# Will this change to a Trainium2 kernel pass its check?

The kernel runs 3 model parts in a row (ditl, santa, persimmon) on the 8 cores of one Trainium2 chip. It is written with Tile and Bass and kept as a source tree under src/, which a build step joins into one file. The check builds it, runs it in the instruction-level simulator with the race detector on, and compares the outputs with a reference. The source before the change passes.

## The change

~~~diff
--- a/src/ditl/layer.py
+++ b/src/ditl/layer.py
@@ -37,7 +37,6 @@
         env.stream.hold()
         weights.k(env, (1,))
         weights.v(env)
-        weights.mod(env, 1)
         mod.columns(env, m, 0, 1)
         ln.scale_first(env, m, turned)
         consts.build_sums(env)
@@ -52,9 +51,8 @@
                     exchange.scatter(cc, 2, dst[rows, h], own[rows], "R p S t -> S p R t", wait=last, acquire=dst[:])
         qkv.values(env, m)
         exchange.scatter(cc, 3, m.v[:, :, :, 0:64], m.vo[:].rearrange("p s (h f) -> p s h f", h=2), "R p S h f -> S p R h f", acquire=m.v[:])
-        mod.compute(env, m, 1, 1)
-        exchange.gather(cc, 4, m.z1[:], m.part1[:], "R i f -> S R (i f)")
         env.stream.hold()
+        weights.mod(env, 1)
         weights.out(env)
         weights.up(env, range(0, 8))
         mod.load_gates(env, m)
@@ -62,10 +60,11 @@
         attention.run(env, m)
         for g, mix in enumerate((m.mix0, m.mix1)):
             exchange.scatter(cc, 5, m.mixes[:, :, g, :], mix[:], "R p (S i) -> S p R i", wait=g == 1, acquire=m.mixes[:])
-        warm.up(env, 6, 7)
+        mod.compute(env, m, 1, 1)
+        exchange.gather(cc, 4, m.z1[:], m.part1[:], "R i f -> S R (i f)")
+        warm.up(env, 14, 7)
         mod.columns(env, m, 1, 1)
         mod.gate(env, m, 0, 0)
-        warm.up(env, 4, 7)
 def feed_forward_half(env, load_next):
     m = env.ditl
     out.run(env, m)
~~~

## Review

The change moves weights.mod, mod.compute and exchange.gather later in src/ditl/layer.py and alters the warm.up calls. What does the layer file do before the change: which steps stand around the moved lines, and in what order?

~~~text
$ cat -n src/ditl/layer.py | sed -n '1,80p'
1	from src.common import columns, consts, exchange, tokens, warm
2	from src.common.types import ACT, ALL
3	from src.ditl import attention, ffn, ln, mod, out, plan, qkv, weights
4	from src.santa import weights as santa_weights
5	def start(env):
6	    nc, m = env.nc, env.ditl
7	    nc.scalar.preload_act_table(ACT.Tanh)
8	    weights.mod(env, 0)
9	    mod.load(env, m)
10	    for i, (p, n, rows) in enumerate(tokens.own_rows(env.ins["ditl_x"], env.pid)):
11	        (nc.sync, nc.scalar)[i % 2].dma_start(out=m.x[p : p + n, :], in_=rows)
12	    weights.q(env)
13	    weights.k(env, (0,))
14	def vectors(env):
15	    pack = columns.Pack(env.ditl.rows)
16	    for name in ("b_mod", "b_q", "b_k", "b_up"):
17	        pack.load(env.nc.gpsimd, name, env.ins["ditl_" + name])
18	    qkv.load(env, env.ditl)
19	    return pack
20	def attention_half(env):
21	    nc, tc = env.nc, env.tc
22	    m = env.ditl = env.arena.table("a", plan.TABLE)
23	    nc.vector.memset(m.v[:], 1.0)
24	    landing = [m.z0[:], m.z1[:], m.q[0:64, 0], m.q[64:128, 1], m.k[0:64, 0], m.k[64:128, 1], m.v[:, :, :, 0:64], m.mixes[:]]
25	    with tc.collective(replica_groups=ALL, shared_outs=landing, sems=6) as cc:
26	        start(env)
27	        c = consts.build(env)
28	        pack = vectors(env)
29	        mod.silu(env, m)
30	        mod.compute(env, m, 0, 1)
31	        exchange.gather(cc, 0, m.z0[:], m.part0[:], "R i f -> S R (i f)")
32	        turned = ln.first(env, m)
33	        consts.build_rest(env)
34	        pack.turn(nc, env.arena.bank(7), c.ident)
35	        pack.out(nc, m.bmod[:], "b_mod", "b_up")
36	        qkv.prepare(env, m)
37	        env.stream.hold()
38	        weights.k(env, (1,))
39	        weights.v(env)
40	        weights.mod(env, 1)
41	        mod.columns(env, m, 0, 1)
42	        ln.scale_first(env, m, turned)
43	        consts.build_sums(env)
44	        warm.up(env, 5, 7)
45	        for i, (name, own, dst) in enumerate((("q", m.qo, m.q), ("k", m.ko, m.k))):
46	            qkv.turned(env, m, name, own, 48 + 8 * i, i)
47	            for h in range(2):
48	                rows, last = slice(64 * h, 64 * h + 64), h == 1
49	                if i == 0:
50	                    exchange.scatter(cc, 1, dst[rows, h], own[rows].rearrange("p s (g i) -> p s g i", g=2), "R p S g i -> S p g R i", wait=last, acquire=dst[:])
51	                else:
52	                    exchange.scatter(cc, 2, dst[rows, h], own[rows], "R p S t -> S p R t", wait=last, acquire=dst[:])
53	        qkv.values(env, m)
54	        exchange.scatter(cc, 3, m.v[:, :, :, 0:64], m.vo[:].rearrange("p s (h f) -> p s h f", h=2), "R p S h f -> S p R h f", acquire=m.v[:])
55	        mod.compute(env, m, 1, 1)
56	        exchange.gather(cc, 4, m.z1[:], m.part1[:], "R i f -> S R (i f)")
57	        env.stream.hold()
58	        weights.out(env)
59	        weights.up(env, range(0, 8))
60	        mod.load_gates(env, m)
61	        warm.up(env, 8, 7)
62	        attention.run(env, m)
63	        for g, mix in enumerate((m.mix0, m.mix1)):
64	            exchange.scatter(cc, 5, m.mixes[:, :, g, :], mix[:], "R p (S i) -> S p R i", wait=g == 1, acquire=m.mixes[:])
65	        warm.up(env, 6, 7)
66	        mod.columns(env, m, 1, 1)
67	        mod.gate(env, m, 0, 0)
68	        warm.up(env, 4, 7)
69	def feed_forward_half(env, load_next):
70	    m = env.ditl
71	    out.run(env, m)
72	    mod.gate(env, m, 1, 0)
73	    warm.up(env, 5, 7)
74	    out.norm_second(env, m)
75	    env.stream.hold()
76	    santa_weights.projections(env)
77	    weights.down(env, range(0, 2))
78	    load_next(env)
79	    ffn.up(env, m)
80	    weights.down(env, range(2, 8))
~~~

The layer file runs mod.compute(1) and gather 4 before attention.run, and columns and gate after scatter 5. What does src/ditl/mod.py do: which tiles, banks and engines do compute, columns, load_gates and gate use?

~~~text
$ cat -n src/ditl/mod.py | sed -n '1,80p'
1	from src.common.section import section
2	from src.common.types import ACT, ADD, MUL
3	from src.ditl import config as cfg
4	TILES = (16, 32)
5	def load(env, m):
6	    env.nc.scalar.dma_start(out=m.cond[:], in_=env.ins["ditl_cond"][:, :])
7	def load_gates(env, m):
8	    for g, first in enumerate((cfg.GATE1, cfg.GATE2)):
9	        env.nc.sync.dma_start(out=m.bgate[:, g, :], in_=env.ins["ditl_b_mod"][first : first + 1024].unsqueeze(0))
10	def silu(env, m):
11	    nc, c, ps = env.nc, env.consts, env.arena.bank(1)[:, 0:1]
12	    nc.scalar.activation(m.th[:], m.cond[:], ACT.Tanh, scale=0.5)
13	    nc.vector.tensor_scalar(out=m.th[:], in0=m.th[:], scalar1=1.0, scalar2=0.5, op0=ADD, op1=MUL)
14	    nc.vector.tensor_tensor(out=m.srow[:], in0=m.th[:], in1=m.cond[:], op=MUL)
15	    nc.tensor.matmul(ps, m.srow[:], c.ones[0:1, 0:1], start=True, stop=True)
16	    nc.vector.tensor_copy(m.sc[:], ps)
17	def compute(env, m, part, which):
18	    nc, c, n, w = env.nc, env.consts, TILES[part], env.stream.get(f"a_mod{part}")
19	    ps, t, rows = env.arena.bank(0), env.arena.bank(1), (m.part0, m.part1)[part]
20	    with section(env, f"a_mod{part}", which) as s:
21	        for i in range(n):
22	            last = nc.tensor.matmul(ps[:, i : i + 1], w[:, i * 128 : (i + 1) * 128], m.sc[:], start=True, stop=True)
23	        nc.vector.wait_ge(s.pe.sem, s.pe.up(last))
24	        nc.tensor.wait_ge(s.dve.sem, s.dve.up(nc.vector.tensor_copy(m.own[:, 0:n], ps[:, 0:n])))
25	        k = s.pe.up(nc.tensor.transpose(t[0:n, 0:128], m.own[:, 0:n], c.ident32[:]))
26	        nc.vector.wait_ge(s.pe.sem, k)
27	        s.dve.up(nc.vector.tensor_copy(rows[:], t[0:n, 0:128]))
28	        s.free(s.pe, w, m.sc, m.own, c.ident32, *env.arena.banks(0))
29	        s.free(s.dve, m.own, rows, *env.arena.banks(0))
30	def columns(env, m, part, which):
31	    nc, c, n, z = env.nc, env.consts, TILES[part], (m.z0, m.z1)[part]
32	    ps, first = env.arena.bank(0), 16 * part
33	    with section(env, f"a_columns{part}", which) as s:
34	        for i in range(n):
35	            last = nc.tensor.matmul(ps[:, i : i + 1], z[:, i * 128 : (i + 1) * 128], c.ones[0:8, 0:1], start=True, stop=True)
36	        if part == 0:
37	            env.stream.go(nc.tensor)
38	        nc.vector.wait_ge(s.pe.sem, s.pe.up(last))
39	        k = s.dve.up(nc.vector.tensor_tensor(out=m.cols[:, first : first + n], in0=ps[:, 0:n], in1=m.bmod[:, first : first + n], op=ADD))
40	        nc.vector.wait_ge(s.dve.sem, k)
41	        scale = m.cols[:, (cfg.C_SCALE1, cfg.C_SCALE2)[part] :][:, 0:8]
42	        s.dve.up(nc.vector.tensor_scalar_add(scale, scale, 1.0))
43	        s.free(s.pe, z, c.ones, *env.arena.banks(0))
44	        s.free(s.dve, m.cols, m.bmod, *env.arena.banks(0))
45	def gate(env, m, g, which):
46	    nc, c, a, first = env.nc, env.consts, env.arena, (cfg.GATE1, cfg.GATE2)[g] - 2048
47	    out = (m.gate0, m.gate1)[g]
48	    with section(env, f"a_gate{g}", which) as s:
49	        for half in range(2):
50	            bank, cols = a.bank(4 + half), slice(first + half * 512, first + half * 512 + 512)
51	            nc.tensor.matmul(bank, c.ones[0:8, :], m.z1[:, cols], start=True, stop=False)
52	            n = s.pe.up(nc.tensor.matmul(bank, c.ones[0:1, :], m.bgate[:, g, half * 512 : (half + 1) * 512], start=False, stop=True))
53	            nc.scalar.wait_ge(s.pe.sem, n)
54	            s.act.up(nc.scalar.copy(out[:, half * 512 : (half + 1) * 512], bank))
55	        s.free(s.pe, m.z1, m.bgate, c.ones, *a.banks(4, 5))
56	        s.free(s.act, out, *a.banks(4, 5))
~~~

mod.compute works in banks 0 and 1, and mod.columns releases a hold on the stream with stream.go for part 0. Where in src/ are hold, go and get of the stream defined and called?

~~~text
$ grep -rnE 'stream\.|def (hold|go|get|put|load|take)|class Stream' src
src/ditl/layer.py:37:        env.stream.hold()
src/ditl/layer.py:57:        env.stream.hold()
src/ditl/layer.py:75:    env.stream.hold()
src/ditl/mod.py:5:def load(env, m):
src/ditl/mod.py:7:def load_gates(env, m):
src/ditl/mod.py:18:    nc, c, n, w = env.nc, env.consts, TILES[part], env.stream.get(f"a_mod{part}")
src/ditl/mod.py:37:            env.stream.go(nc.tensor)
src/ditl/attention.py:15:                env.stream.go(nc.tensor)
src/ditl/weights.py:4:    env.stream.load(f"a_mod{part}", [128, cols.stop - cols.start], lambda t: [(t[:], env.ins["ditl_w_mod"][:, cols])], slot=part)
src/ditl/weights.py:7:        env.stream.load(f"a_{name}{j}", [128, 4, 1024], lambda t, j=j: [(t[:], tiled(env.ins[f"ditl_w_{name}"], 4 * j, 4))], slot=slots[j])
src/ditl/weights.py:19:        env.stream.load(f"a_up{j}", [128, 8, 512], lambda t, part=part: [(t[:], tiled(env.ins["ditl_w_up"], 0, 8, part))], slot=(10, 11, 0, 1, 2, 3, 4, 5)[j])
src/ditl/ffn.py:11:            ps, w = a.bank(4 + j % 4), env.stream.get(f"a_up{j}")
src/ditl/ffn.py:32:            w = env.stream.get(f"a_down{k // 4}")
src/ditl/qkv.py:4:def load(env, m):
src/ditl/qkv.py:14:    ws = [env.stream.get(f"a_{name}{j}") for j in range(2)]
src/ditl/qkv.py:37:    ws = [env.stream.get(f"a_v{j}") for j in range(2)]
src/ditl/out.py:15:    ws = [env.stream.get(f"a_o{j}") for j in range(2)]
src/ditl/out.py:24:                env.stream.go(nc.tensor)
src/common/bias.py:1:def load(eng, rows, vectors):
src/common/stream.py:6:class Stream:
src/common/stream.py:12:    def hold(self):
src/common/stream.py:20:    def go(self, engine):
src/common/stream.py:23:    def load(self, name, shape, srcs, slot):
src/common/stream.py:36:    def get(self, name):
src/common/columns.py:5:    def load(self, eng, name, vector):
src/santa/layer.py:7:def load(env):
src/santa/layer.py:27:        env.stream.hold()
src/santa/layer.py:32:        env.stream.hold()
src/santa/layer.py:65:    stream.hold()
src/santa/layer.py:71:            stream.pause()
src/santa/layer.py:77:            stream.pause()
src/santa/layer.py:88:        stream.pause()
src/santa/layer.py:93:        stream.pause()
src/santa/layer.py:98:        stream.pause()
src/santa/layer.py:100:        stream.pause()
src/santa/layer.py:105:        stream.pause()
src/santa/layer.py:109:        stream.pause()
src/santa/layer.py:115:        stream.pause()
src/santa/layer.py:121:        stream.pause()
src/santa/fold.py:5:def load(env, m):
(70 lines in all)
~~~

The layer file calls weights.mod, weights.k, weights.v, weights.out and weights.up, and the change moves weights.mod behind the second hold. What does src/ditl/weights.py do for each: which slot and which size?

~~~text
$ cat -n src/ditl/weights.py | sed -n '1,60p'
1	from src.common.weights import tiled
2	def mod(env, part):
3	    cols = (slice(0, 2048), slice(2048, 6144))[part]
4	    env.stream.load(f"a_mod{part}", [128, cols.stop - cols.start], lambda t: [(t[:], env.ins["ditl_w_mod"][:, cols])], slot=part)
5	def rows(env, name, slots, js=None):
6	    for j in js if js is not None else range(len(slots)):
7	        env.stream.load(f"a_{name}{j}", [128, 4, 1024], lambda t, j=j: [(t[:], tiled(env.ins[f"ditl_w_{name}"], 4 * j, 4))], slot=slots[j])
8	def q(env, js=None):
9	    rows(env, "q", (2, 3), js)
10	def k(env, js=None):
11	    rows(env, "k", (4, 5), js)
12	def v(env):
13	    rows(env, "v", (6, 7))
14	def out(env):
15	    rows(env, "o", (8, 9))
16	def up(env, js):
17	    for j in js:
18	        part = (512 * j, 512 * j + 512)
19	        env.stream.load(f"a_up{j}", [128, 8, 512], lambda t, part=part: [(t[:], tiled(env.ins["ditl_w_up"], 0, 8, part))], slot=(10, 11, 0, 1, 2, 3, 4, 5)[j])
20	def down(env, js):
21	    rows(env, "down", (6, 7, 10, 11, 0, 1, 2, 3), js)
~~~

The grep located Stream in src/common/stream.py, and weights.py puts a_mod1 in slot 1 and also a_up3 in slot 1; weights.up now stands before mod.compute(1), the reader of a_mod1. Another hazard so far: the hold that mod1 now waits behind. How do load, get, hold and go treat a slot that is loaded again?

~~~text
$ cat -n src/common/stream.py | sed -n '1,60p'
1	from src.common.types import BF16, KB
2	SLOT = 8 * KB
3	SLOTS = 12
4	RING = 104 * KB
5	CACHE = 80 * KB
6	class Stream:
7	    def __init__(self, env):
8	        self.env, self.loads = env, {}
9	        self.sems = [env.tc.alloc_semaphore(f"slot{i}") for i in range(SLOTS + 3)]
10	        self.gate, self.held, self.opened, self.passed = env.tc.alloc_semaphore("gate"), 0, 0, 0
11	        self.paused = env.tc.alloc_semaphore("paused")
12	    def hold(self):
13	        self.held += 1
14	    def pause(self):
15	        self.held += 1
16	        self.passed = self.held
17	        with self.env.tc.tile_critical(name="pause", done={(self.paused, 1): []}):
18	            self.env.nc.sync.wait_ge(self.gate, self.held)
19	            self.env.nc.sync.nop().then_inc(self.paused, 1)
20	    def go(self, engine):
21	        self.opened += 1
22	        engine.nop().then_inc(self.gate, 1)
23	    def load(self, name, shape, srcs, slot):
24	        at = RING + slot * SLOT if slot < SLOTS else CACHE + (slot - SLOTS) * SLOT
25	        t = self.env.arena.place(f"w_{name}", shape, BF16, at)
26	        parts, done, sem = srcs(t), {}, self.sems[slot]
27	        with self.env.tc.tile_critical(name=f"load_{name}", done=done):
28	            if self.passed < self.held:
29	                self.passed = self.held
30	                self.env.nc.sync.wait_ge(self.gate, self.held)
31	            for view, src in parts:
32	                self.env.nc.sync.dma_start(out=view, in_=src).then_inc(sem, 16)
33	            done[(sem, 16 * len(parts))] = [t[:]]
34	        self.loads[name] = t
35	        return t
36	    def get(self, name):
37	        return self.loads[name]
~~~

stream.py line 24 sets a place from the slot number, line 25 calls arena.place and line 37 returns the stored tile unchecked. So a_up3 takes the bytes of a_mod1, both in slot 1, before mod.compute(1). How do arena.place and the bank functions treat overlapping tiles?

~~~text
$ cat -n src/common/arena.py | sed -n '1,28p'
1	from src.common.types import F32, KB, P
2	SLAB = 207 * KB
3	BANK = 512
4	class Arena:
5	    def __init__(self, nc, stack):
6	        self.nc = nc
7	        self.base = -(-nc.sbuf_base // 32) * 32
8	        self.slab = stack.enter_context(nc.sbuf_tensor("slab", [P, SLAB // 4], F32))
9	        assert nc.sbuf_base == self.base + SLAB
10	        pairs = [nc.alloc_psum_tensor(f"pair{i}", [P, 2, BANK], F32) for i in range(2)]
11	        self.psum = [pairs[0], pairs[0], pairs[1], pairs[1], *(nc.alloc_psum_tensor(f"bank{i}", [P, 1, BANK], F32) for i in range(4, 8))]
12	    def place(self, name, shape, dtype, at):
13	        size = 4 if dtype == F32 else 2
14	        for d in shape[1:]:
15	            size *= d
16	        assert at % 32 == 0 and at + size <= SLAB, (name, at, size)
17	        return self.nc.alloc_sbuf_tensor_at(name, list(shape), dtype, offset=self.base + at)
18	    def table(self, layer, rows):
19	        out = Table()
20	        for name, (shape, dtype, at) in rows.items():
21	            setattr(out, name, self.place(f"{layer}_{name}", shape, dtype, at))
22	        return out
23	    def bank(self, i, n=1):
24	        return self.psum[i][:, :, :] if n == 2 else self.psum[i][:, i % 2 if i < 4 else 0, :]
25	    def banks(self, *which):
26	        return list({id(self.psum[i]): self.psum[i] for i in which}.values())
27	class Table:
28	    pass
~~~

stream.py shows holds as a counter awaited on the sync queue. mod.compute takes its weight tile from the stream, and attention.run releases the second hold at line 15 of its file, per the grep. Where does the release stand, and which banks and tiles does attention.run use and wait on?

~~~text
$ cat -n src/ditl/attention.py | sed -n '1,58p'
1	from src.ditl.pipeline import Pipeline, Unit
2	from src.common.section import section
3	from src.common.types import AX, BF16, MUL
4	from src.ditl import config as cfg
5	def unit(env, m, g, h):
6	    nc, c, index = env.nc, env.consts, 2 * g + h
7	    lo, free = 64 * h, 64 - 64 * h
8	    queries = m.q[:, h, g].rearrange("p r i -> p (r i)")
9	    keys = m.k[:, h].rearrange("p r t -> p (r t)")
10	    def score(i):
11	        def f(pair, b):
12	            q = queries[:, i * 128 : (i + 1) * 128]
13	            last = nc.tensor.matmul(pair[:, b, :], q, keys[:, b * 512 : (b + 1) * 512], start=True, stop=True)
14	            if index + i + b == 0:
15	                env.stream.go(nc.tensor)
16	            return last
17	        return f
18	    def maxima(i):
19	        return lambda pair: (pair.rearrange("p b f -> p (b f)"), m.mw[:, index, free + i : free + i + 1])
20	    def key(j):
21	        def f(bank):
22	            last = nc.tensor.matmul(bank, keys[:, j * 128 : (j + 1) * 128], queries, start=True, stop=True)
23	            return last, bank, m.pt[:, index % 2, j, :]
24	        return f
25	    def turn(t):
26	        return nc.tensor.transpose(t, m.mw[:, index, :], c.ident[:])
27	    def shift(t):
28	        out = queries[free : free + 64].rearrange("p (b f) -> p b f", b=4)
29	        src = t[free : free + 64].unsqueeze(1).broadcast_to([64, 4, 128])
30	        return nc.vector.tensor_tensor(out=out, in0=src, in1=c.blocks[free : free + 64], op=MUL)
31	    def weigh(j, bank):
32	        for i in range(4):
33	            last = nc.tensor.matmul(bank[:, 65 * i : 65 * i + 65], m.pt[:, index % 2, j, i * 128 : (i + 1) * 128], m.v[:, j, h, :],
34	                                    start=j == 0 and i == 0, stop=j == 7, skip_group_check=True)
35	        return last
36	    def norm(s, bank):
37	        out = bank[:, 0:260].rearrange("p (t f) -> p t f", t=4)
38	        rec = m.rec[:, index, :]
39	        n = s.dve.up(nc.vector.reciprocal(rec, out[:, :, 64]))
40	        nc.vector.wait_ge(s.dve.sem, n)
41	        s.dve.up(nc.vector.tensor_tensor(out=m.mixq[:, 4 * g : 4 * g + 4, lo : lo + 64], in0=out[:, :, 0:64],
42	                                         in1=rec.unsqueeze(2).broadcast_to([128, 4, 64]), op=MUL))
43	    def after(s, bank, n):
44	        t, mix = bank.bitcast(BF16)[:, 0:512], (m.mix0, m.mix1)[g]
45	        nc.tensor.wait_ge(s.dve.sem, n)
46	        for i in range(4):
47	            last = nc.tensor.transpose(t[:, i * 128 : (i + 1) * 128], m.mixq[:, 4 * g + i, :], c.ident[:])
48	        nc.scalar.wait_ge(s.pe.sem, s.pe.up(last))
49	        s.act.up(nc.scalar.copy(mix[:], t))
50	        s.free(s.act, mix)
51	    return Unit([score(i) for i in range(4)], [maxima(i) for i in range(4)], turn, shift, [key(j) for j in range(8)], weigh, norm, after if h else None)
52	def run(env, m):
53	    c = env.consts
54	    with section(env, "a_attention") as s:
55	        Pipeline(env, s, cfg.SCALE).run([unit(env, m, g, h) for g in range(2) for h in range(2)])
56	        s.free(s.pe, m.q, m.k, m.v, m.pt, m.mw, m.mixq, c.ident, *env.arena.banks(*range(8)))
57	        s.free(s.dve, m.q, m.mw, m.rec, m.mixq, c.blocks, *env.arena.banks(*range(8)))
58	        s.free(s.act, m.pt, *env.arena.banks(*range(8)))
~~~

arena.place puts tiles at given addresses with no test of overlap, and uses alloc_sbuf_tensor_at. Open: a_up3 is loaded into slot 1 before a_mod1 is read. Does the docs folder say how such tensors, and overlapping ones, are tracked?

~~~text
$ grep -rnE 'sbuf_tensor_at|alloc_sbuf_tensor|raw tensor|nc\.sbuf_tensor|another tensor|other tensor'"'"'s|same bytes|last use' docs/trainium-docs/programming-models
(library or docs, not printed)
~~~

The docs grep pointed to 02-tile.md line 154 on alloc_sbuf_tensor_at tensors of different names on shared bytes, which are treated as aliases. How does Tile order accesses to such aliases at the edge of a critical section, in traced order or by a kept lifetime?

~~~text
$ cat -n docs/trainium-docs/programming-models/02-tile.md | sed -n '136,190p'
(library or docs, not printed)
~~~

attention.py line 15 releases the gate with the first score matmul, and the pipeline file runs the units. Open is whether the load of a_mod1, which now waits for that gate, can block the attention: where do the pipeline's engines wait, and on what?

~~~text
$ cat -n src/ditl/pipeline.py | sed -n '1,70p'
1	from src.common.types import ACT, AX, BF16, MAX
2	TURNED = slice(448, 512)
3	class Unit:
4	    def __init__(self, scores, maxima, turn, shift, keys, weigh, norm, after=None):
5	        self.scores, self.maxima, self.turn, self.shift = scores, maxima, turn, shift
6	        self.keys, self.weigh, self.norm, self.after = keys, weigh, norm, after
7	class Pipeline:
8	    def __init__(self, env, s, scale):
9	        self.env, self.nc, self.s, self.scale = env, env.nc, s, scale
10	        self.read, self.freed = [0, 0], [0, 0]
11	        self.tiles = self.copied = 0
12	        self.late = None
13	    def out(self, k):
14	        return self.env.arena.bank(6 + k % 2)
15	    def score(self, units, k, step):
16	        if k >= len(units):
17	            return
18	        nc, s, unit, i = self.nc, self.s, units[k], step // 2
19	        pair = self.env.arena.bank(2 * (i % 2), 2)
20	        if step % 2 == 0:
21	            nc.tensor.wait_ge(s.dve.sem, self.read[i % 2])
22	        last = unit.scores[i](pair, step % 2)
23	        if step % 2:
24	            nc.vector.wait_ge(s.pe.sem, s.pe.up(last))
25	            src, dst = unit.maxima[i](pair)
26	            self.read[i % 2] = self.maxed = s.dve.up(nc.vector.tensor_reduce(out=dst, in_=src, axis=AX, op=MAX, negate=True))
27	    def turn(self, unit, k):
28	        nc, s, t = self.nc, self.s, self.out(k)[:, TURNED].bitcast(BF16)
29	        nc.tensor.wait_ge(s.dve.sem, self.maxed)
30	        nc.tensor.wait_ge(s.act.sem, self.copied)
31	        nc.vector.wait_ge(s.pe.sem, s.pe.up(unit.turn(t)))
32	        self.ready = s.dve.up(unit.shift(t))
33	    def weigh(self, units, k, j, n):
34	        nc, s, unit = self.nc, self.s, units[k]
35	        nc.tensor.wait_ge(s.act.sem, n)
36	        last = unit.weigh(j, self.out(k))
37	        if j == 7:
38	            nc.vector.wait_ge(s.pe.sem, s.pe.up(last))
39	            unit.norm(s, self.out(k))
40	            self.late = (unit, self.out(k), s.dve.n) if unit.after else None
41	    def run(self, units):
42	        nc, s = self.nc, self.s
43	        for step in range(8):
44	            self.score(units, 0, step)
45	        self.turn(units[0], 0)
46	        for step in range(2):
47	            self.score(units, 1, step)
48	        before = None
49	        for k, unit in enumerate(units):
50	            nc.tensor.wait_ge(s.dve.sem, self.ready)
51	            for j in range(8):
52	                b = self.tiles % 2
53	                self.tiles += 1
54	                nc.tensor.wait_ge(s.act.sem, self.freed[b])
55	                last, src, dst = unit.keys[j](self.env.arena.bank(4 + b))
56	                nc.scalar.wait_ge(s.pe.sem, s.pe.up(last))
57	                self.freed[b] = s.act.up(nc.scalar.activation(dst, src, ACT.Exp, scale=self.scale))
58	                if j == 7 and k + 1 < len(units):
59	                    self.turn(units[k + 1], k + 1)
60	                self.score(units, k + 1 + (j > 5), (j + 2) % 8)
61	                if before:
62	                    self.weigh(units, *before)
63	                before = (k, j, self.freed[b])
64	                if j == 2 and self.late:
65	                    late, bank, count = self.late
66	                    late.after(s, bank, count)
67	                    self.late, self.copied = None, s.act.n
68	        self.weigh(units, *before)
69	        late, bank, count = self.late
70	        late.after(s, bank, count)
~~~

The pipeline's engines wait on the section's own counts, as printed. By 02-tile.md line 154, for critical sections with done=, tensors that alloc_sbuf_tensor_at placed on shared bytes under different names are aliases, save one whose SBTensorHandle the kernel builds itself; outside such a section's body and at its edges, Tile treats their accesses as if they overlapped within a single tensor. So the load of a_up3 into slot 1, traced first, likely comes before mod.compute(1) reads a_mod1. The remaining question is how the simulator reports a read of bytes that another tensor has written since. Which lines of its source concern uninitialised or foreign reads by tensor?

~~~text
$ grep -rnE 'shadow.init|shadow_init|[Uu]ninitiali|init_shadow|memory_owner|tensor_id' lib/concourse
(library or docs, not printed)
~~~

The check option check_uninitialized_reads is on by default at bass_interp_rust.pyi line 453. Do lines of bass_interp_rust.pyi name a read that is checked per tensor?

~~~text
$ grep -rnE 'uninit|Uninit|tensor name|owner|overlap|initialized' lib/concourse/bass_interp_rust.pyi
(library or docs, not printed)
~~~

The stub lines name check_uninitialized_reads and mark_initialized_by_host, which takes a memory reference by name, so a check per tensor is likely, but the lines do not show its rule. Slot 1 is overwritten by a_up3 before mod.compute(1) reads a_mod1. Does the check report this as a bad read, or only as wrong outputs?

## Verdict

1. The change puts the load of a_mod1 behind the second hold, ahead of weights.out and weights.up, and mod.compute(1) with gather 4 behind attention and scatter 5.
2. ditl/weights.py line 4 gives a_mod1 slot 1; line 19 gives a_up3 slot 1 as well. stream.py line 24 makes one address of both, and arena.py line 17 places them there under two names.
3. Before, layer.py line 55 read a_mod1 ahead of line 59, so the load of a_up3 followed that read. Now a_up3 is traced first. At the edges of the critical sections Tile treats accesses to such aliases as if they overlapped within a single tensor, so the likely order is: a_mod1 load, a_up3 load, then the matmuls of mod.py line 22. No wait restores the lost bytes, and stream.get (line 37) returns the old tile unchecked. This weighs most: the matmuls read a tensor whose 8 KB now belong to a_up3. The simulator likely stops there as a bad read; its rule was not seen, so wrong values remains open.
4. Deadlock: the hold is released by the first score matmul (attention.py line 15), which stands ahead of mod.compute(1); the waits in pipeline.py are on the section's own counts. A block is unlikely.

Forecast: bad read.

## The check

~~~text
tile_stack_ditl_santa_persimmon.py: 50 modules, 1711 lines
E   concourse.bass_interp.WorkerFailure: Worker process crashed during simulation: 1 (exit code 1), 2 (exit code 1), 3 (exit code 1), 4 (exit code 1), 5 (exit code 1), 6 (exit code 1), 7 (exit code 1), 8 (exit code 1)
E   Worker 1 raised RuntimeError: Attempt to read data for sbuf tensor timed_kernel/w_a_mod1_536 (id: 67) accessed memory that's potentially conflicting with
E     - timed_kernel/w_a_up3_567 (debug: Some(OpDebugInfo(OpDebugInfoData { op_name: None, tensorizer_id: None, filename: Some("tile_stack_ditl_santa_persimmon.py"), lineno: Some(35), bass_funcname: Some("common_arena__Arena.place"), kernel_name: Some("test_tile_stack_ditl_santa_persimmon:timed_kernel"), 
E    [len(self.mem_ids) = 194]
E   caused by RuntimeError: in instruction I-1039: OpDebugInfo(OpDebugInfoData { op_name: None, tensorizer_id: None, filename: Some("tile_stack_ditl_santa_persimmon.py"), lineno: Some(592), bass_funcname: Some("ditl_mod__compute"), kernel_name: Some("test_tile_stack_ditl_santa_persimmon:timed_kernel"), 
E   (The other workers' errors are in this exception's `raised`, and on stderr.)
1 failed
~~~

## Finding the cause

The check stopped at the read of a_mod1 after a_up3, in mod.compute, as a bad read. A candidate cure is to give a_mod1 a slot that is idle until after mod.compute(1), such as slot 6 of a_v0. Does qkv.values free its a_v tiles?

~~~text
$ cat -n src/ditl/qkv.py | sed -n '1,49p'
1	from src.common import bias
2	from src.common.section import section
3	from src.common.types import ACT, ADD
4	def load(env, m):
5	    bias.load(env.nc.gpsimd, m.brow, [env.ins[name][:] for name in ("ditl_b_v", "ditl_b_o", "ditl_b_down")])
6	def prepare(env, m):
7	    nc = env.nc
8	    for h, lo in ((0, 64), (1, 0)):
9	        nc.vector.memset(m.q[lo : lo + 64, h], 0.0)
10	        nc.vector.memset(m.k[lo : lo + 64, h], 1.0)
11	    nc.vector.memset(m.mw[:], 0.0)
12	def turned(env, m, name, out, first, which):
13	    nc, a = env.nc, env.arena
14	    ws = [env.stream.get(f"a_{name}{j}") for j in range(2)]
15	    banks = (0, 1) if name == "q" else (4, 5)
16	    with section(env, f"a_{name}", which) as s:
17	        for half, b in enumerate(banks):
18	            ps = a.bank(b)
19	            for i in range(4):
20	                for k in range(8):
21	                    w = ws[k // 4][:, k % 4, (4 * half + i) * 128 : (4 * half + i + 1) * 128]
22	                    last = nc.tensor.matmul(ps[:, i * 128 : (i + 1) * 128], w, m.h[:, k, :], start=k == 0, stop=k == 7)
23	            n, pairs = s.pe.up(last), slice(4 * half, 4 * half + 4)
24	            col = m.bmod[:, first + 4 * half : first + 4 * half + 4]
25	            if half == 0:
26	                nc.vector.wait_ge(s.pe.sem, n)
27	                s.dve.up(nc.vector.tensor_tensor(out=out[:, pairs, :], in0=ps.rearrange("p (s t) -> p s t", s=4), in1=col.unsqueeze(2).broadcast_to([128, 4, 128]), op=ADD))
28	            else:
29	                nc.scalar.wait_ge(s.pe.sem, n)
30	                for i in range(4):
31	                    s.act.up(nc.scalar.activation(out[:, 4 + i, :], ps[:, i * 128 : (i + 1) * 128], ACT.Identity, bias=col[:, i : i + 1]))
32	        s.free(s.pe, m.h, *ws, *a.banks(*banks))
33	        s.free(s.dve, out, m.bmod, *a.banks(banks[0]))
34	        s.free(s.act, out, m.bmod, *a.banks(banks[1]))
35	def values(env, m):
36	    nc, a, c = env.nc, env.arena, env.consts
37	    ws = [env.stream.get(f"a_v{j}") for j in range(2)]
38	    with section(env, "a_v") as s:
39	        for half in range(2):
40	            ps, cols = a.bank(6 + half), slice(512 * half, 512 * half + 512)
41	            bias.start(nc, ps, c.ones, m.brow, 0, cols)
42	            for k in range(8):
43	                last = nc.tensor.matmul(ps, m.h[:, k, :], ws[k // 4][:, k % 4, cols], start=False, stop=k == 7)
44	            eng, up, copy = ((nc.vector, s.dve, nc.vector.tensor_copy), (nc.scalar, s.act, nc.scalar.copy))[half]
45	            eng.wait_ge(s.pe.sem, s.pe.up(last))
46	            up.up(copy(m.vo[:, 4 * half : 4 * half + 4, :].rearrange("p s f -> p (s f)"), ps))
47	        s.free(s.pe, m.h, m.brow, c.ones, *ws, *a.banks(6, 7))
48	        s.free(s.dve, m.vo, *a.banks(6))
49	        s.free(s.act, m.vo, *a.banks(7))
~~~

Slots 6 and 7 serve a_v0, a_v1, a_down0 and a_down1 by the lines of src/ditl/weights.py. Which further loads in src/ name a slot, and at what point could one of them take slot 6?

~~~text
$ grep -rnE 'slot|SLOT' src
src/ditl/layer.py:81:def finish(env, cc, slot):
src/ditl/layer.py:83:    exchange.gather(cc, slot, env.y0_all[:, :, :], m.y[:], "R p f -> S R p f")
src/ditl/weights.py:4:    env.stream.load(f"a_mod{part}", [128, cols.stop - cols.start], lambda t: [(t[:], env.ins["ditl_w_mod"][:, cols])], slot=part)
src/ditl/weights.py:5:def rows(env, name, slots, js=None):
src/ditl/weights.py:6:    for j in js if js is not None else range(len(slots)):
src/ditl/weights.py:7:        env.stream.load(f"a_{name}{j}", [128, 4, 1024], lambda t, j=j: [(t[:], tiled(env.ins[f"ditl_w_{name}"], 4 * j, 4))], slot=slots[j])
src/ditl/weights.py:19:        env.stream.load(f"a_up{j}", [128, 8, 512], lambda t, part=part: [(t[:], tiled(env.ins["ditl_w_up"], 0, 8, part))], slot=(10, 11, 0, 1, 2, 3, 4, 5)[j])
src/common/stream.py:2:SLOT = 8 * KB
src/common/stream.py:3:SLOTS = 12
src/common/stream.py:9:        self.sems = [env.tc.alloc_semaphore(f"slot{i}") for i in range(SLOTS + 3)]
src/common/stream.py:23:    def load(self, name, shape, srcs, slot):
src/common/stream.py:24:        at = RING + slot * SLOT if slot < SLOTS else CACHE + (slot - SLOTS) * SLOT
src/common/stream.py:26:        parts, done, sem = srcs(t), {}, self.sems[slot]
src/common/exchange.py:4:def _land(cc, slot, inc, wait, acquire, sources=()):
src/common/exchange.py:5:    key = (id(cc), slot)
src/common/exchange.py:8:        cc.wait_inc(cc.sems[slot], Due.total.pop(key), acquire=[acquire], acquire_for_writing=list(sources))
src/common/exchange.py:9:def gather(cc, slot, dst, src, pattern, wait=True, acquire=None):
src/common/exchange.py:10:    inc = cc.remote_dma_broadcast_einops(dst, src, remote_sem=cc.sems[slot], repeat=pattern)
src/common/exchange.py:11:    _land(cc, slot, inc, wait, dst if acquire is None else acquire)
src/common/exchange.py:12:def scatter(cc, slot, dst, src, pattern, wait=True, acquire=None, **sizes):
src/common/exchange.py:13:    inc = cc.remote_dma_broadcast_einops(dst, src, remote_sem=cc.sems[slot], rearrange=pattern, sizes=sizes or None)
src/common/exchange.py:14:    _land(cc, slot, inc, wait, dst if acquire is None else acquire)
src/common/exchange.py:15:def reduce(cc, slot, dst, src, pattern, **sizes):
src/common/exchange.py:16:    inc = cc.remote_dma_broadcast_einops(dst, src, remote_sem=cc.sems[slot], reduce=pattern, op=ADD, sizes=sizes or None)
src/common/exchange.py:17:    _land(cc, slot, inc, True, dst, [src])
src/santa/layer.py:52:def down(env, cc, slot, g, nb):
src/santa/layer.py:55:    exchange.scatter(cc, slot, getattr(m, f"z{nb}")[:], part[:], "R (S i) t f -> S (R i) t f", i=16)
src/santa/layer.py:56:def add_up(env, cc, slot, g, nb, which):
src/santa/layer.py:59:    exchange.gather(cc, slot, env.y1[g][nb], y, "R p f -> S R p f")
src/santa/weights.py:4:    load("b_kv", [128, 2, 2, 8, 128], lambda t: [(t[:, i], ins[n].rearrange("(h p k) c -> p h k c", **shape)) for i, n in enumerate(("santa_w_k", "santa_w_v"))], slot=8)
src/santa/weights.py:5:    load("b_q", [128, 2, 8, 256], lambda t: [(t[:], ins["santa_w_q"].rearrange("(h p k) c -> p h k c", **shape))], slot=9)
src/santa/weights.py:8:        env.stream.load(f"b_o{j}", [128, 2, 2048], lambda t, j=j: [(t[:], tiled(env.ins["santa_w_o"], 2 * j, 2))], slot=4 + j)
src/santa/weights.py:11:        env.stream.load(f"b_up{j}", [128, 4, 1024], lambda t, j=j: [(t[:], tiled(env.ins["santa_w_up"], 4 * j, 4))], slot=j)
src/santa/weights.py:14:        env.stream.load(f"b_down{j}", [128, 2, 2048], lambda t, j=j: [(t[:], tiled(env.ins["santa_w_down"], 2 * j, 2))], slot=4 + j)
src/persimmon/layer.py:19:def share(env, cc, slot):
src/persimmon/layer.py:20:    exchange.gather(cc, slot, env.persimmon.hs[:], env.persimmon.h[:], "R p k t -> S p R k t")
src/persimmon/layer.py:34:def mix(env, cc, slot):
src/persimmon/layer.py:35:    exchange.gather(cc, slot, env.persimmon.mixes[:], env.persimmon.mix[:], "R p k t -> S p R k t")
src/persimmon/layer.py:36:def output(env, cc, slot):
src/persimmon/layer.py:39:    exchange.gather(cc, slot, m.ys[:], m.y[:], "R p f -> S p R f")
(44 lines in all)
~~~

The printed output names worker 1, tensor w_a_mod1 and tensor w_a_up3. Do the other workers' errors in check.log name w_a_mod1 as well?

~~~text
$ grep -rnE 'Attempt to read|RuntimeError|conflicting|Race|[Dd]eadlock' check.log
17:RuntimeError: in instruction I-1039: OpDebugInfo(OpDebugInfoData { op_name: None, tensorizer_id: None, filename: Some("tile_stack_ditl_santa_persimmon.py"), lineno: Some(592), bass_funcname: Some("ditl_mod__compute"), kernel_name: Some("test_tile_stack_ditl_santa_persimmon:timed_ke
33:RuntimeError: Attempt to read data for sbuf tensor timed_kernel/w_a_mod1_536 (id: 67) accessed memory that's potentially conflicting with
37:RuntimeError: in instruction I-1039: OpDebugInfo(OpDebugInfoData { op_name: None, tensorizer_id: None, filename: Some("tile_stack_ditl_santa_persimmon.py"), lineno: Some(592), bass_funcname: Some("ditl_mod__compute"), kernel_name: Some("test_tile_stack_ditl_santa_persimmon:timed_ke
53:RuntimeError: Attempt to read data for sbuf tensor timed_kernel/w_a_mod1_536 (id: 67) accessed memory that's potentially conflicting with
57:RuntimeError: in instruction I-1039: OpDebugInfo(OpDebugInfoData { op_name: None, tensorizer_id: None, filename: Some("tile_stack_ditl_santa_persimmon.py"), lineno: Some(592), bass_funcname: Some("ditl_mod__compute"), kernel_name: Some("test_tile_stack_ditl_santa_persimmon:timed_ke
73:RuntimeError: Attempt to read data for sbuf tensor timed_kernel/w_a_mod1_536 (id: 67) accessed memory that's potentially conflicting with
77:RuntimeError: in instruction I-1039: OpDebugInfo(OpDebugInfoData { op_name: None, tensorizer_id: None, filename: Some("tile_stack_ditl_santa_persimmon.py"), lineno: Some(592), bass_funcname: Some("ditl_mod__compute"), kernel_name: Some("test_tile_stack_ditl_santa_persimmon:timed_ke
93:RuntimeError: Attempt to read data for sbuf tensor timed_kernel/w_a_mod1_536 (id: 67) accessed memory that's potentially conflicting with
97:RuntimeError: in instruction I-1039: OpDebugInfo(OpDebugInfoData { op_name: None, tensorizer_id: None, filename: Some("tile_stack_ditl_santa_persimmon.py"), lineno: Some(592), bass_funcname: Some("ditl_mod__compute"), kernel_name: Some("test_tile_stack_ditl_santa_persimmon:timed_ke
113:RuntimeError: Attempt to read data for sbuf tensor timed_kernel/w_a_mod1_536 (id: 67) accessed memory that's potentially conflicting with
117:RuntimeError: in instruction I-1039: OpDebugInfo(OpDebugInfoData { op_name: None, tensorizer_id: None, filename: Some("tile_stack_ditl_santa_persimmon.py"), lineno: Some(592), bass_funcname: Some("ditl_mod__compute"), kernel_name: Some("test_tile_stack_ditl_santa_persimmon:timed_k
133:RuntimeError: Attempt to read data for sbuf tensor timed_kernel/w_a_mod1_536 (id: 67) accessed memory that's potentially conflicting with
[cut]
~~~

layer.py line 75 calls the santa projections before weights.down, after mod.compute(1) in traced order. Which slots do the loads of src/santa/weights.py take?

~~~text
$ cat -n src/santa/weights.py | sed -n '1,14p'
1	from src.common.weights import tiled
2	def projections(env):
3	    ins, load, shape = env.ins, env.stream.load, dict(p=128, k=8)
4	    load("b_kv", [128, 2, 2, 8, 128], lambda t: [(t[:, i], ins[n].rearrange("(h p k) c -> p h k c", **shape)) for i, n in enumerate(("santa_w_k", "santa_w_v"))], slot=8)
5	    load("b_q", [128, 2, 8, 256], lambda t: [(t[:], ins["santa_w_q"].rearrange("(h p k) c -> p h k c", **shape))], slot=9)
6	def out(env, js):
7	    for j in js:
8	        env.stream.load(f"b_o{j}", [128, 2, 2048], lambda t, j=j: [(t[:], tiled(env.ins["santa_w_o"], 2 * j, 2))], slot=4 + j)
9	def up(env, js):
10	    for j in js:
11	        env.stream.load(f"b_up{j}", [128, 4, 1024], lambda t, j=j: [(t[:], tiled(env.ins["santa_w_up"], 4 * j, 4))], slot=j)
12	def down(env):
13	    for j in range(4):
14	        env.stream.load(f"b_down{j}", [128, 2, 2048], lambda t, j=j: [(t[:], tiled(env.ins["santa_w_down"], 2 * j, 2))], slot=4 + j)
~~~

Line 77 of layer.py calls load_next, which is santa.load. What do that function and the start of the santa layer load?

~~~text
$ cat -n src/santa/layer.py | sed -n '1,66p'
1	from src.common import exchange, warm
2	from src.common.types import ALL
3	from src.ditl import layer as ditl
4	from src.persimmon import layer as persimmon
5	from src.persimmon import weights as persimmon_weights
6	from src.santa import attention, ffn, fold, ln, out, plan, qkv, weights
7	def load(env):
8	    env.santa = env.arena.table("b", plan.TABLE)
9	    env.pack_b = fold.load(env, env.santa)
10	    env.nc.vector.memset(env.santa.mixes[:], 0.0)
11	def early(env):
12	    nc, m = env.nc, env.santa
13	    env.pack_b.turn(nc, env.arena.bank(3), env.consts.ident)
14	    fold.bias(env, m)
15	    weights.out(env, range(4))
16	def attention_half(env):
17	    tc, m, x = env.tc, env.santa, env.ditl.y
18	    warm.up(env, 6, 7)
19	    ln.first(env, m, x)
20	    env.pack_b.out(env.nc, m.cols[:], "b_q", "b_m")
21	    fold.bias_out(env, m)
22	    with tc.collective(replica_groups=ALL, shared_outs=[m.xs0[:], m.xs1[:], m.kvs[:], m.mixes[:]], sems=4) as cc:
23	        exchange.gather(cc, 0, m.xs1[:], m.xt[:, 1], "R p k i -> S p R k i")
24	        qkv.keys_values(env, m)
25	        exchange.gather(cc, 2, m.kvs[:], m.kv[:], "R p k t -> S p R k t")
26	        exchange.gather(cc, 1, m.xs0[:], m.xt[:, 0], "R p k i -> S p R k i")
27	        env.stream.hold()
28	        weights.out(env, range(4, 8))
29	        weights.up(env, (0, 1))
30	        out.load(env, m)
31	        persimmon.load(env)
32	        env.stream.hold()
33	        weights.up(env, (2, 3))
34	        persimmon_weights.keys(env)
35	        warm.up(env, 12, 3)
36	        qkv.queries(env, m)
37	        qkv.order(env, m)
38	        attention.run(env, m)
39	        for g, mix in ((1, m.mix1), (0, m.mix0)):
40	            exchange.scatter(cc, 3, m.mixes[:, :, :, 64 * g : 64 * g + 48], mix[:], "R p h (S i) -> S p R h i", wait=g == 0, acquire=m.mixes[:])
41	    warm.up(env, 20, 3)
42	    at = {name: env.pack_b.at[name][0] for name in env.pack_b.at}
43	    with tc.collective(replica_groups=ALL, shared_outs=[env.y0_all[:, :, :], m.h2s1[:]], sems=2) as cc:
44	        ditl.finish(env, cc, 1)
45	        out.run(env, m, x, (at["g_m"], at["b_m"]))
46	        exchange.gather(cc, 0, m.h2s1[:], m.h2[:, 1], "R p k i -> S p R k i")
47	    env.b_up = at["b_up"]
48	    out.add_bias(env, m)
49	    for j in range(3):
50	        persimmon.turn_keys(env, j)
51	    warm.up(env, 14, 7)
52	def down(env, cc, slot, g, nb):
53	    m = env.santa
54	    part = ffn.down(env, m, g, nb)
55	    exchange.scatter(cc, slot, getattr(m, f"z{nb}")[:], part[:], "R (S i) t f -> S (R i) t f", i=16)
56	def add_up(env, cc, slot, g, nb, which):
57	    m = env.santa
58	    y = ffn.add_up(env, m, g, nb, which, env.persimmon.work if g else None)
59	    exchange.gather(cc, slot, env.y1[g][nb], y, "R p f -> S R p f")
60	def store(env, g, nb):
61	    cols = slice(nb * 512, (nb + 1) * 512)
62	    env.nc.sync.dma_start(out=env.outs[1][384 * g : 384 * g + 384, cols].rearrange("(r i) f -> r i f", i=48), in_=env.y1[g][nb])
63	def block_1(env):
64	    tc, m, stream = env.tc, env.santa, env.stream
65	    stream.hold()
66	    weights.down(env)
~~~

The printed lines of check.log name w_a_mod1 at each bad read; the second tensor is not on them. src/santa/weights.py puts b_kv and b_q in slots 8 and 9, and in slot 6 a_v0 is followed by a_down0 of weights.down. The slot grep shows 40 of its 44 lines. Where in lib/concourse/tile.py is wait_inc defined?

~~~text
$ grep -rnE 'def wait_inc|def remote_dma_broadcast_einops|wait_inc\(' lib/concourse/tile.py
(library or docs, not printed)
~~~

The moved mod.compute(1) uses which 1, while other sections also use which values. Which sections in src/ditl use which 1?

~~~text
$ grep -rnE 'section\(env' src/ditl
src/ditl/mod.py:20:    with section(env, f"a_mod{part}", which) as s:
src/ditl/mod.py:33:    with section(env, f"a_columns{part}", which) as s:
src/ditl/mod.py:48:    with section(env, f"a_gate{g}", which) as s:
src/ditl/ln.py:20:    with section(env, "a_ln1") as s:
src/ditl/ln.py:29:    with section(env, "a_ln1b") as s:
src/ditl/attention.py:54:    with section(env, "a_attention") as s:
src/ditl/ffn.py:8:    with section(env, "a_up") as s:
src/ditl/ffn.py:28:    with section(env, "a_down", 1) as s:
src/ditl/qkv.py:16:    with section(env, f"a_{name}", which) as s:
src/ditl/qkv.py:38:    with section(env, "a_v") as s:
src/ditl/out.py:16:    with section(env, "a_out", 1) as s:
src/ditl/out.py:31:    with section(env, "a_ln2", 1) as s:
~~~

tile.py defines wait_inc at line 727, which was not opened, so what else waits behind gather 4 stays open; the section grep shows a_out, a_ln2 and a_down with which 1, and mod.py passes its own which. Does a_mod1 in slot 6 pass the check with the moved order kept?

The message names a read of w_a_mod1 in ditl_mod__compute that finds bytes of w_a_up3. src/ditl/weights.py line 4 puts a_mod1 in slot 1, and line 19 puts a_up3 in slot 1. The change moved mod.compute(env, m, 1, 1) behind attention.run, but left weights.up(env, range(0, 8)) ahead of it. So Tile orders the load of a_mod1, then the load of a_up3, then the matmuls, which read overwritten bytes. The move of mod.compute sets it off. Slot 6 is idle there: a_v0 is read by qkv.values, which is traced before the load of a_mod1 and frees its weights at qkv.py line 47, and a_down0 is loaded after the third hold, behind mod.compute(1).

~~~diff
--- a/src/ditl/weights.py
+++ b/src/ditl/weights.py
@@ -1,7 +1,7 @@
 from src.common.weights import tiled
 def mod(env, part):
     cols = (slice(0, 2048), slice(2048, 6144))[part]
-    env.stream.load(f"a_mod{part}", [128, cols.stop - cols.start], lambda t: [(t[:], env.ins["ditl_w_mod"][:, cols])], slot=part)
+    env.stream.load(f"a_mod{part}", [128, cols.stop - cols.start], lambda t: [(t[:], env.ins["ditl_w_mod"][:, cols])], slot=(0, 6)[part])
 def rows(env, name, slots, js=None):
     for j in js if js is not None else range(len(slots)):
         env.stream.load(f"a_{name}{j}", [128, 4, 1024], lambda t, j=j: [(t[:], tiled(env.ins[f"ditl_w_{name}"], 4 * j, 4))], slot=slots[j])
~~~

The check likely passes: a_mod1 keeps its bytes in slot 6 until mod.compute(1) has read them, a_up3 no longer shares them, and a_down0 waits for that read. The moved gather 4 and its wait behind scatter 5 are the part that is least certain.

~~~text
tile_stack_ditl_santa_persimmon.py: 50 modules, 1711 lines
Relative error of output 0 in the simulator: 2.339e-03
Relative error of output 1 in the simulator: 4.617e-03
Relative error of output 2 in the simulator: 4.890e-03
1 passed
~~~

## Why

src/ditl/weights.py gave slot 1 to both a_mod1 and a_up3, and src/common/stream.py turns the slot number into the address. The change moved mod.compute(env, m, 1, 1) behind attention.run but left weights.up(env, range(0, 8)) ahead of attention.run, so the load of a_up3 came to stand in the source between the load of a_mod1 and its matmuls. The check stopped in ditl_mod__compute, at a read of w_a_mod1 potentially conflicting with w_a_up3. With slot=(0, 6)[part] as the one edit and the moved order kept, the check passed, which bears out the shared slot as the cause.

To carry away: in these versions, the read of a_mod1 failed where another load into its slot stood in the source between its load and mod.compute(1), and held where none did.

Read before the verdict: src/ditl/layer.py:1-80, src/ditl/mod.py:1-80, src/ditl/weights.py:1-60, src/common/stream.py:1-60, src/common/arena.py:1-28, src/ditl/attention.py:1-58, docs/trainium-docs/programming-models/02-tile.md:136-190, src/ditl/pipeline.py:1-70.
